# Will this change to a Trainium2 kernel pass its check?

The kernel runs 4 model parts in a row (deberta, fastc, griffin, zamba) on the 8 cores of one Trainium2 chip. It is written with Tile and Bass and kept as a source tree under src/, which a build step joins into one file. The check builds it, runs it in the instruction-level simulator with the race detector on, and compares the outputs with a reference. The source before the change passes.

## The change

~~~diff
--- a/src/common/warm.py
+++ b/src/common/warm.py
@@ -7,9 +7,11 @@
     k.nc.gpsimd.memset(k.sb("zeros", [128, N], BF)[:], 0.0)
 def keep(k, bank, count):
     on(k, k.ps(bank, [128, N], F32)[:], count)
-def follow(k, bank, tiles):
+def follow(k, bank, tiles, count=2):
     for tile in tiles:
-        k.nc.tensor.matmul(k.ps(bank, [128, 256], F32)[:], lhsT=k["ident32"][: tile.shape[0]], rhs=tile, start=True, stop=True)
+        ps = k.ps(bank, [128, 256], F32)
+        for _ in range(count):
+            k.nc.tensor.matmul(ps[:], lhsT=k["ident32"][: tile.shape[0]], rhs=tile, start=True, stop=True)
 def on(k, ps, count):
     for _ in range(count):
         k.nc.tensor.matmul(ps, lhsT=k["ident"][:], rhs=k["zeros"][:], start=True, stop=True)
--- a/src/griffin/mlp.py
+++ b/src/griffin/mlp.py
@@ -21,20 +21,23 @@
         k.nc.scalar.activation(out=gl[:], in_=t[:], func=AF.Gelu_apprx_tanh)
     def unit(self, m):
         self.k.nc.vector.tensor_tensor(out=self.hid[:, m, :], in0=self.ps[m, 1][:], in1=self.gl[m][:], op=ALU.mult)
-    def gated(self, first=lambda: None, second=lambda: None, third=lambda: None):
+    def gated(self, *between):
+        between = list(between)
+        def other():
+            if between:
+                between.pop(0)()
+        self.product(0, 0)
         self.product(0, 1)
+        other()
+        self.norm()
         self.gate(0)
-        self.product(1, 0)
-        first()
-        self.unit(0)
-        self.product(1, 1)
-        self.gate(1)
-        self.product(2, 0)
-        self.unit(1)
-        second()
-        self.product(2, 1)
-        third()
-        self.gate(2)
+        for m in (1, 2):
+            self.product(m, 0)
+            other()
+            self.unit(m - 1)
+            self.product(m, 1)
+            other()
+            self.gate(m)
         self.unit(2)
     def down(self):
         k, w, hid, part = self.k, self.k.stream.get("g_down"), self.hid, self.k.sb("g_part", [128, KD, HALF])
--- a/src/griffin/recurrent.py
+++ b/src/griffin/recurrent.py
@@ -22,11 +22,11 @@
     act(out=thr[1][both], in_=extra[both], func=AF.Tanh, bias=hb[both, 2:3], scale=0.5)
     act(out=keep[1][e], in_=thr[1][e], func=AF.Exp, bias=hc[e, 1:2], scale=hc[e, 1:2])
     act(out=thi[:], in_=i[:], func=AF.Tanh, bias=hb[:, 1:2], scale=0.5)
-    return keep, (thi, thr[1][f])
+    return keep, (thi, thr[1][f]), [thr[0][:], keep[0][:], thr[1][both], keep[1][e], thi[:]]
 def scan(k, half, sums, ucs, sides):
     nc, dve = k.nc, k.nc.vector
     part = (MAIN, EXT)
-    keep, thi = decay(k, sums)
+    keep, thi, made = decay(k, sums)
     q, iu, trail = ([k.sb("g_" + x, [128, HALF], F32) for _ in part] for x in ("q", "iu", "trail"))
     for i, n in enumerate(part):
         dve.scalar_tensor_tensor(out=q[i][:n], in0=keep[i][:n], scalar=-0.25, in1=keep[i][:n], op0=ALU.mult, op1=ALU.mult)
@@ -45,6 +45,6 @@
         ts = k.sb("g_ts", [128, HALF])
         dve.tensor_tensor(out=ts[:n], in0=trail[i][:n], in1=sides[i][:n], op=ALU.mult)
         sends.append(lambda post=post, ts=ts: post(k, "t", half, ts))
-    k.t["g_trails"], k.t["g_made"] = trail, [keep[0][:], keep[1][:EXT], thi[0][:], trail[0][:]]
+    k.t["g_trails"], k.t["g_made"] = trail, [*made, trail[0][:]]
     return sends
 
--- a/src/schedule.py
+++ b/src/schedule.py
@@ -82,6 +82,7 @@
     g_inproj.prepare(k)
     z_inputs.build_rest(k)
     k.idle(8, True)
+    warm.keep(k, 7, 4)
     g_inproj.residual(k)
     parts = [g_inproj.project(k, half) for half in range(2)]
     k.window.deliver(k["y1"][:])
@@ -101,14 +102,10 @@
         send()
     k.idle(7)
     k.t["g_hiddens"] = hiddens = [g_mlp.Hidden(k, half, banks) for banks in [Banks(k, [0, 1, 2, 3])] for half in range(2)]
-    hiddens[0].product(0, 0)
-    hiddens[0].norm()
-    squares = []
-    hiddens[0].gated(lambda: squares.append(g_output.project(k, 1)))
-    g_output.send_squares(k, 1, squares[0])
+    squares, nothing = [], lambda: None
+    hiddens[0].gated(nothing, lambda: squares.append(g_output.project(k, 1)), lambda: g_output.send_squares(k, 1, squares[0]))
     k.table(ROOT)
     hiddens[0].down()
-    hiddens[1].norm()
 def zamba(k):
     y2, y3 = [export.columns(k, 2, 2, 128, half) for half in range(2)], [export.tile(k, "y3_all", 256) for _ in range(2)]
     last = k["g_hiddens"][1]
@@ -116,8 +113,7 @@
     def block():
         g_mlp.finish(k, 0)
         squares.append(z_inproj.gather(k))
-    last.product(0, 0)
-    last.gated(second=block, third=lambda: z_inproj.send_squares(k, squares[0]))
+    last.gated(lambda: None, block, lambda: z_inproj.send_squares(k, squares[0]))
     k.table(ROOT)
     z_inproj.prepare(k)
     last.down()
~~~

## Review

The change moves norm and the hooks among the MLP products and adds warm-up matmuls, among them some on bank 7. In which order does src/schedule.py issue the griffin and zamba blocks?

~~~text
$ cat -n src/schedule.py | sed -n '60,139p'
60	    load_later_inputs(k)
61	    d_output.run(k)
62	    return d_mlp.run(k, lambda: f_inputs.build(k), lambda: f_inputs.turn(k))
63	def fastc(k, rest):
64	    y0 = export.rows(k, 0, 96, 768)
65	    f_qkv.expect(k, y0)
66	    def behind_norm():
67	        rest()
68	        z_inputs.patterns(k)
69	    f_ffn.first(k, lambda: build_griffin(k), behind_norm)
70	    f_qkv.run(k, lambda: build_zamba(k))
71	    f_attention.run(k)
72	    f_output.run(k)
73	    f_conv.run(k)
74	    export.store(k, 0, y0)
75	    z_inputs.fold_weights(k)
76	    k.t["y1_root"] = y1 = export.rows(k, 1, 96, 512)
77	    g_inproj.expect(k, y1)
78	    f_ffn.second(k, lambda: (g_inputs.fold_weights(k), k.table(ROOT)))
79	    f_tail.run(k)
80	def griffin(k):
81	    g_inproj.gather(k)
82	    g_inproj.prepare(k)
83	    z_inputs.build_rest(k)
84	    k.idle(8, True)
85	    g_inproj.residual(k)
86	    parts = [g_inproj.project(k, half) for half in range(2)]
87	    k.window.deliver(k["y1"][:])
88	    export.store(k, 1, k["y1_root"])
89	    k.idle(3)
90	    g_channels.expect(k, **z_inproj.destinations(k))
91	    k.table(AF.Exp)
92	    sums = [g_recurrent.gates(k, half, banks) for half, banks in enumerate(((0, 1, 2), (3, 6, 7)))]
93	    sends = [g_recurrent.scan(k, half, sums[half], *parts[half]) for half in range(1)]
94	    for send in sends[0]:
95	        send()
96	    sends.append(g_recurrent.scan(k, 1, sums[1], *parts[1]))
97	    k.table(ROOT)
98	    warm.follow(k, 3, k["g_made"])
99	    g_output.send_squares(k, 0, g_output.project(k, 0))
100	    for send in sends[1]:
101	        send()
102	    k.idle(7)
103	    k.t["g_hiddens"] = hiddens = [g_mlp.Hidden(k, half, banks) for banks in [Banks(k, [0, 1, 2, 3])] for half in range(2)]
104	    hiddens[0].product(0, 0)
105	    hiddens[0].norm()
106	    squares = []
107	    hiddens[0].gated(lambda: squares.append(g_output.project(k, 1)))
108	    g_output.send_squares(k, 1, squares[0])
109	    k.table(ROOT)
110	    hiddens[0].down()
111	    hiddens[1].norm()
112	def zamba(k):
113	    y2, y3 = [export.columns(k, 2, 2, 128, half) for half in range(2)], [export.tile(k, "y3_all", 256) for _ in range(2)]
114	    last = k["g_hiddens"][1]
115	    squares = []
116	    def block():
117	        g_mlp.finish(k, 0)
118	        squares.append(z_inproj.gather(k))
119	    last.product(0, 0)
120	    last.gated(second=block, third=lambda: z_inproj.send_squares(k, squares[0]))
121	    k.table(ROOT)
122	    z_inproj.prepare(k)
123	    last.down()
124	    k.idle(len(k.jobs))
125	    def behind(i):
126	        if i == 0:
127	            z_ssd.split_run(k)
128	            z_inproj.residual(k)
129	            k.stream.advance("z.proj", k["z_h"][0:1, 0, 0:16])
130	        if i == 3:
131	            z_output.expect(k, *y2, *y3)
132	            z_ssd.token_columns(k)
133	            k.window.deliver(g_mlp.rows(k, 0)[:])
134	            export.store(k, 2, y2[0])
135	    z_inproj.project(k, behind)
136	    z_ssd.scaled_values(k)
137	    z_ssd.products(k)
138	    z_ssd.spreads(k)
139	    z_ssd.fades(k)
~~~

Line 103 of src/schedule.py gives both Hidden objects one Banks object over banks 0 to 3. What do product, norm, gate and unit in src/griffin/mlp.py read and write?

~~~text
$ cat -n src/griffin/mlp.py | sed -n '1,56p'
1	from src.common import pipeline, rms
2	from src.common.kit import AF, ALU, BF, F32
3	from src.common.matmul import accumulate, add_up
4	from src.common.pipeline import Product
5	from src.griffin.config import D, EPS, HALF, KD, MH, TOKENS
6	N_BANK = 7
7	class Hidden:
8	    def __init__(self, k, half, banks):
9	        self.k, self.half, self.banks, self.ps, self.gl = k, half, banks, {}, {}
10	        self.hid = k.sb("g_hid", [128, MH, HALF])
11	    def product(self, m, up):
12	        k, w = self.k, self.k.stream.get("g_up" if up else "g_gate")
13	        ps = self.ps[m, up] = self.banks.take([128, HALF], F32)
14	        accumulate(k.nc, ps[:], [(w[:, f, m * 128 : (m + 1) * 128], k[f"g_hall{self.half}"][:, f, :]) for f in range(KD)])
15	    def norm(self):
16	        self.rb = self.k.t[f"g_rb{self.half}"] = rms.inverse(self.k, "g", N_BANK, self.k[f"g_ss{self.half}"], D, EPS)
17	    def gate(self, m):
18	        k, t = self.k, self.k.sb("g_t", [128, HALF], F32)
19	        gl = self.gl[m] = k.sb("g_gl", [128, HALF], F32)
20	        k.nc.vector.tensor_tensor(out=t[:], in0=self.ps[m, 0][:], in1=self.rb[:], op=ALU.mult)
21	        k.nc.scalar.activation(out=gl[:], in_=t[:], func=AF.Gelu_apprx_tanh)
22	    def unit(self, m):
23	        self.k.nc.vector.tensor_tensor(out=self.hid[:, m, :], in0=self.ps[m, 1][:], in1=self.gl[m][:], op=ALU.mult)
24	    def gated(self, first=lambda: None, second=lambda: None, third=lambda: None):
25	        self.product(0, 1)
26	        self.gate(0)
27	        self.product(1, 0)
28	        first()
29	        self.unit(0)
30	        self.product(1, 1)
31	        self.gate(1)
32	        self.product(2, 0)
33	        self.unit(1)
34	        second()
35	        self.product(2, 1)
36	        third()
37	        self.gate(2)
38	        self.unit(2)
39	    def down(self):
40	        k, w, hid, part = self.k, self.k.stream.get("g_down"), self.hid, self.k.sb("g_part", [128, KD, HALF])
41	        products = [Product([(w[:, m, f * 128 : (f + 1) * 128], hid[:, m, :]) for m in range(MH)], part[:, f, :]) for f in range(KD)]
42	        pipeline.run(k, f"g_down{self.half}", products, (4, 5, 6, 7), [w, hid, part], HALF)
43	        k.window.post(f"got{self.half}", part[:], rearrange="R p S t -> S p R t")
44	def finish(k, half):
45	    here = slice(half * HALF, (half + 1) * HALF)
46	    y2T = k["y2T"] if half else k.sb("y2T", [128, TOKENS])
47	    ps, y = k.ps(3 + half, [128, HALF], F32), k.sb("g_y", [128, HALF], F32)
48	    add_up(k, ps[:], k[f"g_got{half}"])
49	    k.nc.vector.tensor_tensor(out=y[:], in0=ps[:], in1=k[f"g_rb{half}"][:], op=ALU.mult)
50	    k.nc.vector.tensor_tensor(out=y2T[:, here], in0=y[:], in1=k["g_x1"][:, here], op=ALU.add)
51	def rows(k, half):
52	    ps, out = k.ps(6, [128, 2, 128], BF), k.sb("g_rows", [128, 2, 128])
53	    for a in range(2):
54	        k.nc.tensor.transpose(ps[:, a, :], k["y2T"][:, half * HALF + a * 128 : half * HALF + (a + 1) * 128], k["ident"][:])
55	    k.nc.vector.tensor_copy(out=out[:], in_=ps[:])
56	    return out
~~~

How do ps and sb resolve to memory in src/common/kit.py?

~~~text
$ cat -n src/common/kit.py | sed -n '1,36p'
1	from concourse import bass, mybir
2	from src.common.exchange import Window
3	BF, F32 = mybir.dt.bfloat16, mybir.dt.float32
4	AF, ALU = mybir.ActivationFunctionType, mybir.AluOpType
5	ROOT = AF.Abs_reciprocal_sqrt
6	ds = bass.ds
7	class Kit:
8	    def __init__(self, tc, ins, outs):
9	        self.tc, self.nc, self.outs = tc, tc.nc, outs
10	        self.ins = {n: h[tuple(slice(None) for _ in h.shape)] for n, h in ins.items()}
11	        self.t, self.owner = {}, {}
12	        self.ranks, self.jobs = {}, []
13	        self.arena = self.stream = self.window = self.counts = None
14	    def rank(self, engine):
15	        if engine not in self.ranks:
16	            self.ranks[engine] = getattr(self.nc, engine).partition_id()
17	        return self.ranks[engine]
18	    def sb(self, name, shape, dtype=BF):
19	        tile = self.arena.sb(name, shape, dtype)
20	        self.t[name] = self.owner[tile[:].tensor.name] = tile
21	        return tile
22	    def ps(self, bank, shape, dtype=F32):
23	        return self.arena.ps(bank, shape, dtype)
24	    def table(self, func):
25	        self.nc.scalar.activation(out=self.sb("spare", [128, 1], F32)[:], in_=self["neghalf"][:], func=func, scale=-1.0)
26	    def later(self, *jobs):
27	        self.jobs += jobs
28	    def idle(self, count, act_only=False):
29	        for _ in range(min(count, len(self.jobs))):
30	            self.jobs.pop(0)(act_only)
31	    def open(self, *roots, **dsts):
32	        if self.window:
33	            self.window.close()
34	        self.window = Window(self, dsts, roots)
35	    def __getitem__(self, name):
36	        return self.t[name]
~~~

src/common/kit.py forwards sb and ps to the arena. How does src/common/arena.py place names and banks?

~~~text
$ cat -n src/common/arena.py | sed -n '1,65p'
1	import random
2	from concourse import bass
3	SBUF_BYTES = 192 * 1024
4	BANK_BYTES = 2048
5	BANKS = 8
6	ALIGN = 32
7	TRIES = 400
8	class Span:
9	    def __init__(self, name, nbytes, first, last=None, copies=1):
10	        self.name, self.first, self.last, self.copies = name, first, last or first, copies
11	        self.nbytes = -(-nbytes // ALIGN) * ALIGN
12	def lay_out(spans, stages):
13	    at = {s: i for i, s in enumerate(stages)}
14	    named = {}
15	    for s in spans:
16	        one = named.setdefault(s.name, (s.nbytes, s.copies, []))
17	        assert one[:2] == (s.nbytes, s.copies) and at[s.first] <= at[s.last], s.name
18	        one[2].append((at[s.first], at[s.last]))
19	    def size(item):
20	        return item[1][0] * item[1][1]
21	    def life(item):
22	        return sum(b - a + 1 for a, b in item[1][2])
23	    seed = random.Random(1)
24	    for _ in range(TRIES):
25	        by_size, by_life, noise = seed.uniform(0.5, 2.5), seed.uniform(0, 3), seed.uniform(0, 1)
26	        order = sorted(named.items(), key=lambda x: -(size(x) ** by_size) * life(x) ** by_life * seed.uniform(1 - noise / 2, 1 + noise))
27	        plan, peak = place(order)
28	        if peak <= SBUF_BYTES:
29	            return plan
30	    use = [sum(size(item) for item in named.items() if any(a <= i <= b for a, b in item[1][2])) // 1024 for i in range(len(stages))]
31	    raise AssertionError(f"no plan fits: KB used by stage are {dict(zip(stages, use))}")
32	def place(items):
33	    placed, plan = [], {}
34	    for name, (nbytes, copies, lives) in items:
35	        size = nbytes * copies
36	        busy = sorted((o, o + n) for o, n, other in placed if any(x <= b and a <= y for a, b in lives for x, y in other))
37	        off = 0
38	        for lo, hi in busy:
39	            if off + size <= lo:
40	                break
41	            off = max(off, hi)
42	        placed.append((off, size, lives))
43	        plan[name] = (off, nbytes, copies)
44	    return plan, max(o + n for o, n, _ in placed)
45	class Arena:
46	    def __init__(self, tc, stack, spans, stages):
47	        self.plan = lay_out(spans, stages)
48	        self.turn = {}
49	        self.sbuf = stack.enter_context(tc.tile_pool(name="arena", bufs=1))
50	        self.psum = stack.enter_context(tc.tile_pool(name="banks", bufs=1, space=bass.MemoryType.PSUM))
51	    def sb(self, name, shape, dtype):
52	        off, nbytes, copies = self.plan[name]
53	        i = self.turn.get(name, 0)
54	        self.turn[name] = i + 1
55	        return self.sbuf.tile(shape, dtype, name=f"{name}_{i}", tag=f"{name}_{i}", offset=off + nbytes * (i % copies))
56	    def ps(self, bank, shape, dtype):
57	        i = self.turn["bank"] = self.turn.get("bank", 0) + 1
58	        return self.psum.tile(shape, dtype, name=f"ps{i}", tag=f"ps{i}", offset=bank * BANK_BYTES)
59	class Banks:
60	    def __init__(self, kit, banks, width=1):
61	        self.kit, self.banks, self.width, self.i = kit, banks, width, 0
62	    def take(self, shape, dtype):
63	        bank = self.banks[self.i % len(self.banks)]
64	        self.i += 1
65	        return self.kit.ps(bank, shape, dtype)
~~~

Hazards now open: A, finish writes bank 3 (3+half, half 0) between product(0,1) and unit(0) of the second Hidden; B, keep on bank 7. Banks.take gives half 1 product(0,1) the eighth turn, bank 3. The earlier lines do not show what Tile does with two live tiles on one bank. Which pages of docs describe pools, offsets, slot release and deadlock?

~~~text
$ grep -rnE 'deadlock|released|overlap|offset=' docs
(library or docs, not printed)
~~~

src/griffin/mlp.py shows finish taking bank 3 for half 0, and the grep put Tile offset rules in docs/trainium-docs/programming-models/02-tile.md from line 48. What do those lines say about reading an older tile after a newer one on the same bytes was written?

~~~text
$ cat -n docs/trainium-docs/programming-models/02-tile.md | sed -n '24,72p'
(library or docs, not printed)
~~~

02-tile.md says a first write on an offset tile waits for the last use of the earlier tile, so add_up of finish would wait for unit(0), emitted later. Does the kernel call manual_schedule, priority or similar, and where is zeros of src/common/warm.py given its stages?

~~~text
$ grep -rnE 'manual_schedule|schedul|priority|TileContext|warm\.|"zeros"|tile_critical|stages' src
src/main.py:1:from src import schedule
src/main.py:9:    schedule.run(tc, ins, outs)
src/deberta/inputs.py:43:        warm.keep(k, 3, 3)
src/deberta/attention.py:36:        warm.keep(k, 1, 2)
src/schedule.py:98:    warm.follow(k, 3, k["g_made"])
src/schedule.py:155:    warm.keep(k, 4, 6)
src/schedule.py:163:        spans = consts.spans(STAGES[0], STAGES[-1]) + warm.spans(STAGES[0], STAGES[-1]) + mlp.spans("d.mlp", "f.ffn2") + d_plan.spans() + f_plan.spans() + g_plan.spans() + z_plan.spans()
src/schedule.py:167:        stack.enter_context(tc.manual_schedule())
src/common/warm.py:5:    return [Span("zeros", 2 * N, first, last)]
src/common/warm.py:7:    k.nc.gpsimd.memset(k.sb("zeros", [128, N], BF)[:], 0.0)
src/common/warm.py:15:        k.nc.tensor.matmul(ps, lhsT=k["ident"][:], rhs=k["zeros"][:], start=True, stop=True)
src/common/arena.py:12:def lay_out(spans, stages):
src/common/arena.py:13:    at = {s: i for i, s in enumerate(stages)}
src/common/arena.py:30:    use = [sum(size(item) for item in named.items() if any(a <= i <= b for a, b in item[1][2])) // 1024 for i in range(len(stages))]
src/common/arena.py:31:    raise AssertionError(f"no plan fits: KB used by stage are {dict(zip(stages, use))}")
src/common/arena.py:46:    def __init__(self, tc, stack, spans, stages):
src/common/arena.py:47:        self.plan = lay_out(spans, stages)
src/common/stream.py:27:    def __init__(self, kit, loads, stages):
src/common/stream.py:29:        self.loads = sorted((load for load in loads if not load.aside), key=lambda load: (stages.index(load.when), not load.urgent))
src/common/stream.py:48:        with k.tc.tile_critical(name="load_" + load.name, done={(sem, DMA_DONE * len(pieces)): [tile]}):
src/common/stream.py:62:        with tc.tile_critical(name=self.name, done={(sem, DMA_DONE * len(self.moves)): [*tiles, *sources]}):
src/common/mlp.py:24:    with k.tc.tile_critical(name=b.name, done=done):
src/common/consts.py:13:    warm.build(k)
src/common/softmax.py:34:        with self.k.tc.tile_critical(name=name, done=done):
src/common/softmax.py:100:            inst = self.nc.tensor.matmul(self.banks[self.spare][:], lhsT=self.k["ident"][:], rhs=self.k["zeros"][:], start=True, stop=True)
src/common/pipeline.py:9:    with k.tc.tile_critical(name=name, done=done):
src/common/norms.py:14:    warm.keep(k, WARM_BANK, dummies)
src/fastc/attention.py:35:    tiles = [k[n] for n in ("f_kT", "f_va", "f_hall", "f_cols", "zeros")] + [*k["f_qTs"], out, *banks, k.stream.get("f_qkv")]
src/fastc/attention.py:44:    warm.keep(k, 3, 9)
src/fastc/qkv.py:62:    warm.keep(k, 3, WAIT)
~~~

The src lines bear on the order that Tile may choose. Where does docs/trainium-docs/programming-models/02-tile.md describe the scheduler, the priorities and the order in which instructions of one engine are emitted?

~~~text
$ grep -rnE 'schedul|priorit|program order|[Dd]eadlock' docs/trainium-docs/programming-models/02-tile.md
(library or docs, not printed)
~~~

The greps gave src/schedule.py line 167 as manual_schedule without engines, and 02-tile.md lines 182 to 208 on written order. Which sections of those lines state what happens when a slot is freed only by a later instruction of the same engine?

~~~text
$ cat -n docs/trainium-docs/programming-models/02-tile.md | sed -n '182,210p'
(library or docs, not printed)
~~~

02-tile.md names the written order as binding per engine inside the region. Does the region of src/schedule.py line 167 cover griffin and zamba, and do the spans of zeros reach from the first stage to the last?

~~~text
$ cat -n src/schedule.py | sed -n '140,172p'
140	    def link(h):
141	        if h < 2:
142	            z_ssd.links(k, *((0, 1), (1, 3))[h])
143	    z_inproj.gates(k, link)
144	    mixes = [z_ssd.mix(k, t) for t in range(2)]
145	    g_mlp.finish(k, 1)
146	    squares = [z_ssd.squares(k, t, ps) for t, (ps, _) in enumerate(mixes)]
147	    z_output.project(k, 0, mixes[0][1])
148	    for t in range(2):
149	        z_output.send_squares(k, t, squares[t])
150	    k.window.deliver(g_mlp.rows(k, 1)[:], 1)
151	    export.store(k, 2, y2[1], 256)
152	    k.table(ROOT)
153	    z_output.project(k, 1, mixes[1][1])
154	    z_output.residual_rows(k)
155	    warm.keep(k, 4, 6)
156	    for t in range(2):
157	        k.window.deliver(z_output.finish(k, t)[:], 2 + t)
158	        export.store(k, 3, y3[t], 128 * t)
159	    k.window.close()
160	def run(tc, ins, outs):
161	    k = Kit(tc, ins, outs)
162	    with ExitStack() as stack:
163	        spans = consts.spans(STAGES[0], STAGES[-1]) + warm.spans(STAGES[0], STAGES[-1]) + mlp.spans("d.mlp", "f.ffn2") + d_plan.spans() + f_plan.spans() + g_plan.spans() + z_plan.spans()
164	        loads = d_plan.loads(k.ins) + f_plan.loads(k.ins) + g_plan.loads(k) + z_plan.loads(k)
165	        k.arena = Arena(tc, stack, spans + [load.span() for load in loads], STAGES)
166	        k.stream, k.counts = Stream(k, loads, STAGES), CountSets(k)
167	        stack.enter_context(tc.manual_schedule())
168	        consts.build(k)
169	        load_inputs(k)
170	        fastc(k, deberta(k))
171	        griffin(k)
172	        zamba(k)
~~~

Hazard A needs the writer of the bank 3 tile of finish, which goes through add_up. Which engine does add_up in src/common/matmul.py use, and on which operands?

~~~text
$ cat -n src/common/matmul.py | sed -n '1,30p'
1	from src.common.kit import F32
2	from src.common.vectors import add_row
3	BANK = 512
4	def accumulate(nc, out, pairs):
5	    last = len(pairs) - 1
6	    for i, (lhsT, rhs) in enumerate(pairs):
7	        nc.tensor.matmul(out, lhsT=lhsT, rhs=rhs, start=i == 0, stop=i == last)
8	def wide(k, banks, n_m, n, weight, moving, n_k, evac):
9	    for m in range(n_m):
10	        ps = banks.take([128, n], F32)
11	        accumulate(k.nc, ps[:], [(weight(kt, m), moving(kt)) for kt in range(n_k)])
12	        evac(m, ps[:])
13	LAST = 8
14	def pieces(k, banks, n, width):
15	    return [(lo, k.ps(bank, [128, min(BANK, width - lo)], F32)[:n]) for bank, lo in zip(banks, range(0, width, BANK))]
16	def narrow(k, parts, stay, weight, n_k, rows=(), last=LAST):
17	    for i, (tile, q, at) in enumerate(rows):
18	        for lo, ps in parts:
19	            add_row(k, ps, (tile, q, at + lo), start=i == 0)
20	    def step(kt, lo, ps):
21	        k.nc.tensor.matmul(ps, lhsT=stay(kt), rhs=weight(kt)[:, lo : lo + ps.shape[1]], start=kt == 0 and not rows, stop=kt == n_k - 1)
22	    split = max(0, n_k - last)
23	    for kt in range(split):
24	        for lo, ps in parts:
25	            step(kt, lo, ps)
26	    for lo, ps in parts:
27	        for kt in range(split, n_k):
28	            step(kt, lo, ps)
29	def add_up(k, ps, got):
30	    accumulate(k.nc, ps, [(k["ident"][:], got[:, r, :]) for r in range(got.shape[1])])
~~~

Hazard B asks who holds bank 7 around the new keep, which stands among the g_inproj calls of src/schedule.py. Where do gather, prepare, residual and project of src/griffin/inproj.py use banks 6 and 7?

~~~text
$ cat -n src/griffin/inproj.py | sed -n '8,62p'
8	def expect(k, root):
9	    k.open(root, h=k.sb("g_h", [128, KB // 2, 2 * 768])[:], rs=k.sb("g_rs", [1, 768], F32)[:], **channels.channel_tiles(k, "u"))
10	def gather(k):
11	    nc, y1 = k.nc, k["y1"]
12	    y1T, sq, ss = k.sb("g_y1T", [128, KB // 2, OWN, 2]), k.sb("g_ysq", [OWN, BLOCK]), k.sb("ln_mv", [128, 2], F32)
13	    def evac(lo, ps):
14	        nc.vector.tensor_copy(out=y1T[:].rearrange("p k t j -> p k j t"), in_=ps[:].rearrange("p (k j) t -> p k j t", j=2))
15	    norms.turn(k, Banks(k, [6]), y1[:], KB, evac)
16	    k.window.post("h", y1T[:].rearrange("p k t j -> p k (t j)"), repeat="R p k f -> S p k (R f)")
17	    nc.scalar.activation(out=sq[:], in_=y1[:], func=AF.Square, accum_out=ss[:OWN, 0:1])
18	    rstd = norms.rstd_of(k, ss[:OWN, 0:1], OWN, EPS, 1.0 / BLOCK)
19	    ps, row = k.ps(7, [128, OWN], F32), k.sb("g_row", [1, OWN], F32)
20	    nc.tensor.matmul(ps[:1], lhsT=rstd, rhs=k["ident32"][:OWN, :OWN], start=True, stop=True)
21	    nc.vector.tensor_copy(out=row[:], in_=ps[:1])
22	    k.window.post("rs", row[:], repeat="R p t -> S p (R t)")
23	def spread(k, half):
24	    ps, rb = k.ps(6 + half, [128, HALF], F32), k.sb("g_rin", [128, HALF], F32)
25	    k.nc.tensor.matmul(ps[:], lhsT=k["ones32"][:1], rhs=k["g_rs"][:, half * HALF : (half + 1) * HALF], start=True, stop=True)
26	    k.nc.scalar.copy(out=rb[:], in_=ps[:])
27	    return rb[:]
28	def prepare(k):
29	    k.t["g_us"] = [k.sb("g_u", [128, TOKENS + PAD]) for _ in range(2)]
30	    cols = k["g_cols_"]
31	    for t, n, bias in ((k["g_us"][0], MAIN, cols.at("b_u")), (k["g_us"][1], EXT, cols.at("yu_e", part=slice(EXT, 2 * EXT)))):
32	        k.nc.vector.tensor_scalar(out=t[:n, :PAD], in0=bias.broadcast_to([n, PAD]), scalar1=-1.0, scalar2=None, op0=ALU.mult)
33	def residual(k):
34	    f = k.rank("gpsimd") % 4
35	    own = k["g_h"][:].rearrange("p k (t j) -> p k t j", j=2)[:, ds(f // 2, 1), :TOKENS, ds(f % 2, 1)]
36	    k.nc.gpsimd.tensor_copy(out=k.sb("g_x", [128, TOKENS])[:], in_=own)
37	def project(k, half):
38	    nc, cols, wf, h, u, cb = k.nc, k["g_cols_"], k["g_wf"], k["g_h"], k["g_us"], k["g_cb"]
39	    banks, first = Banks(k, [0, 1, 2, 3]), half * HALF
40	    rb = spread(k, half)
41	    def product(at, n):
42	        ps = banks.take([128, HALF], F32)
43	        accumulate(nc, ps[:n], [(wf[:, f, at : at + n], norms.pair_part(h, f, first, HALF)) for f in range(KB)])
44	        return ps
45	    here = slice(PAD + first, PAD + first + HALF)
46	    side, uc = ([k.sb(name, [128, HALF]) for _ in range(2)] for name in ("g_side", "g_uc"))
47	    pu = product(MAIN, MAIN)
48	    nc.vector.tensor_tensor(out=u[0][:, here], in0=pu[:], in1=rb, op=ALU.mult)
49	    pe = product(2 * MAIN, 2 * EXT)
50	    nc.vector.tensor_tensor(out=u[1][:EXT, here], in0=pe[EXT : 2 * EXT], in1=rb[EXT : 2 * EXT], op=ALU.mult)
51	    conv = Banks(k, [4, 5])
52	    for i, (diag, n, post) in enumerate((("g_diag", MAIN, channels.post_main), ("g_diag_e", EXT, channels.post_extra))):
53	        ps = conv.take([128, HALF], F32)
54	        convolve(k, ps[:n], k[diag][:], u[i][:n, first : first + HALF + PAD], HALF)
55	        nc.vector.tensor_scalar(out=uc[i][:n], in0=ps[:n], scalar1=cb[:n, i : i + 1], scalar2=None, op0=ALU.add)
56	        post(k, "u", half, uc[i])
57	    py = product(0, MAIN)
58	    for i, (ps, n, bias) in enumerate(((py, MAIN, cols.at("b_y")), (pe, EXT, cols.at("yu_e", part=slice(0, EXT))))):
59	        t = k.sb("g_ty", [128, HALF], F32)
60	        nc.vector.tensor_tensor(out=t[:n], in0=ps[:n], in1=rb[:n], op=ALU.mult)
61	        nc.scalar.activation(out=side[i][:n], in_=t[:n], func=AF.Gelu_apprx_tanh, bias=bias, scale=1.0)
62	    return uc, side
~~~

Hazard A comes to a cycle. What does the check report for the changed kernel?

## Verdict

1. The change makes gated call its second hook, block, after product(1, 0) and before unit(0); before, second ran after unit(1).
2. Both Hidden objects share Banks [0, 1, 2, 3] (src/schedule.py line 103). Half 0 takes six tiles, so product(0, 1) of half 1 is the eighth take: index 7 mod 4 is bank 3. Its last reader is the DVE multiply in unit(0) (src/griffin/mlp.py line 23).
3. block calls finish(k, 0), which takes bank 3 + 0 = 3 (line 47). Its PE add_up must wait for that last use (02-tile.md line 48). The DVE multiply of line 49 reads the add_up result and is written before unit(0).
4. src/schedule.py line 167 fixes the written order on every engine. DVE stands at line 49 waiting for PE, PE waits for unit(0), and unit(0) stands behind line 49 on DVE. 02-tile.md line 206 tells of a refused compile for a slot whose release comes only from a later instruction of the same engine; here the cycle runs over PE and DVE. Before, unit(0) preceded finish, so bank 3 was free.
5. keep on bank 7: zeros spans all stages (src/schedule.py line 163); the row of gather is copied out earlier and spread comes later in written order. Hazard B is closed.
6. The cycle of step 4 weighs most: deadlock at build.

Forecast: deadlock.

## The check

~~~text
tile_stack_deberta_fastc_griffin_zamba.py: 50 modules, 2083 lines
E   concourse.bass_interp.DeadlockException: Deadlock detected!
E   Tile ps174_4143 (needed by I-4145, InstMatmult from src/common/matmul.py:7) is waiting for a slot of tag 'ps174' (without tag= or offset=, a tile's tag is its name) of pool 'banks' (bufs=1); live tiles on the bytes of that tag's free slots: ps171_4116.
E   If tiles on the same bytes must be live at the same time, give one of them other bytes, for example with offset= or a larger ring window.
Core 0 deadlocked waiting for tile slot ps174_4143 (space=PSUM, bytes=262144, tag=Some("ps174_banks_100")) in I-4145
(cores stuck: [0]; every core's waits and its program are in check.log)
1 failed
~~~

## Finding the cause

The check refused the kernel in Tile's scheduler: ps174 of I-4145 waits for the bytes of ps171. Which instructions of check.log wait behind I-4145, and which one stands first on DVE?

~~~text
$ grep -rnE 'ps174|ps171|I-4145|I-4116|I-415[0-9]|I-414[0-9]' check.log
3:Core 0, ins I-4146, InstMatmult from src/common/matmul.py:7 deadlocked waiting for instruction I-4145, InstMatmult from src/common/matmul.py:7 to start in instruction I-4146
4:Core 0, ins I-4147, InstMatmult from src/common/matmul.py:7 deadlocked waiting for instruction I-4146, InstMatmult from src/common/matmul.py:7 to start in instruction I-4147
5:Core 0, ins I-4148, InstMatmult from src/common/matmul.py:7 deadlocked waiting for instruction I-4147, InstMatmult from src/common/matmul.py:7 to start in instruction I-4148
6:Core 0, ins I-4149, InstMatmult from src/common/matmul.py:7 deadlocked waiting for instruction I-4148, InstMatmult from src/common/matmul.py:7 to start in instruction I-4149
7:Core 0, ins I-4150, InstMatmult from src/common/matmul.py:7 deadlocked waiting for instruction I-4149, InstMatmult from src/common/matmul.py:7 to start in instruction I-4150
8:Core 0, ins I-4151, InstMatmult from src/common/matmul.py:7 deadlocked waiting for instruction I-4150, InstMatmult from src/common/matmul.py:7 to start in instruction I-4151
9:Core 0, ins I-4152, InstMatmult from src/common/matmul.py:7 deadlocked waiting for instruction I-4151, InstMatmult from src/common/matmul.py:7 to start in instruction I-4152
10:Core 0, ins I-4153, InstTensorTensor from src/griffin/mlp.py:52 deadlocked waiting for instruction I-4152, InstMatmult from src/common/matmul.py:7 to complete in instruction I-4153
11:Core 0, ins I-4154, InstTensorTensor from src/griffin/mlp.py:53 deadlocked waiting for instruction I-4153, InstTensorTensor from src/griffin/mlp.py:52 to complete in instruction I-4154
12:Core 0, ins I-4155, InstRemoteDMABroadcastHostgenTriggerAnt from src/common/exchange.py:26 deadlocked waiting for instruction I-4154, InstTensorTensor from src/griffin/mlp.py:53 to complete in instruction I-4155
13:Core 0, ins I-4156, InstRemoteWaitInc from src/common/exchange.py:27 deadlocked waiting for instruction I-4155, InstRemoteDMABroadcastHostgenTriggerAnt from src/common/exchange.py:26 to complete in instruction I-4156
14:Core 0, ins I-4158, InstTensorTensor from src/common/rms.py:9 deadlocked waiting for instruction I-4154, InstTensorTensor from src/griffin/mlp.py:53 to complete in instruction I-4158
15:Core 0, ins I-4159, InstTensorTensor from src/griffin/mlp.py:23 deadlocked waiting for instruction I-4158, InstTensorTensor from src/common/rms.py:9 to start in instruction I-4159
16:Core 0, ins I-4161, InstMatmult from src/common/matmul.py:7 deadlocked waiting for instruction I-4152, InstMatmult from src/common/matmul.py:7 to start in instruction I-4161
24:Core 0, ins I-4171, InstMatmult from src/common/rms.py:17 deadlocked waiting for instruction I-4158, InstTensorTensor from src/common/rms.py:9 to complete in instruction I-4171
27:Core 0, ins I-4172, InstTensorCopy from src/common/rms.py:18 deadlocked waiting for instruction I-4159, InstTensorTensor from src/griffin/mlp.py:23 to start in instruction I-4172
[cut]
~~~

Line 42 of src/griffin/mlp.py gives banks 4 to 7 to the down pipeline that runs on either side of finish(k, 0). What does src/common/counts.py record about those bank tiles for a later user of bank 4?

~~~text
$ cat -n src/common/counts.py | sed -n '1,24p'
1	SETS = 3
2	ENGINES = ("pe", "act", "dve", "pool")
3	class Counts:
4	    def __init__(self, kit, sems):
5	        self.nc, self.sems, self.at = kit.nc, sems, dict.fromkeys(ENGINES, 0)
6	        self.engines = {"pe": kit.nc.tensor, "act": kit.nc.scalar, "dve": kit.nc.vector, "pool": kit.nc.gpsimd}
7	    def tick(self, engine, inst):
8	        inst.then_inc(self.sems[engine], 1)
9	        self.at[engine] += 1
10	        return engine, self.at[engine]
11	    def wait(self, engine, mark):
12	        if mark is not None and mark[0] != engine:
13	            self.hold(engine, mark)
14	    def hold(self, engine, mark):
15	        self.engines[engine].wait_ge(self.sems[mark[0]], mark[1])
16	    def done(self, tiles):
17	        return {(self.sems[e], n): list(tiles) for e, n in self.at.items() if n}
18	class CountSets:
19	    def __init__(self, kit):
20	        self.kit, self.turn = kit, 0
21	        self.sets = [{e: kit.tc.alloc_semaphore(f"{e}{i}") for e in ENGINES} for i in range(SETS)]
22	    def take(self):
23	        self.turn += 1
24	        return Counts(self.kit, self.sets[self.turn % SETS])
~~~

check.log shows the cycle: I-4145 waits for ps171, I-4153 (DVE, finish) waits for I-4152, and I-4159 (unit) stands behind I-4158 on DVE. counts.done ties the pipeline tiles to the final counts. Does the check pass with finish on bank 4, outside the product banks?

The message says that ps174, needed by I-4145, waits for the bytes of ps171. ps174 is the bank 3 tile of finish(k, 0), and ps171 is product(0, 1) of the second Hidden, the eighth take from Banks [0, 1, 2, 3]. In check.log the DVE multiply I-4153 of finish waits for I-4152, the last add_up matmul; I-4158 waits for I-4154; and I-4159, the multiply of unit (src/griffin/mlp.py line 23), which last reads ps171, waits for I-4158 to start, since manual_schedule keeps the written order. The cycle is closed. The last.gated line of zamba in src/schedule.py set it off: with the new gated it runs block before unit(0), where the old code ran it after unit(1).

~~~diff
--- a/src/griffin/mlp.py
+++ b/src/griffin/mlp.py
@@ -47,7 +47,7 @@
 def finish(k, half):
     here = slice(half * HALF, (half + 1) * HALF)
     y2T = k["y2T"] if half else k.sb("y2T", [128, TOKENS])
-    ps, y = k.ps(3 + half, [128, HALF], F32), k.sb("g_y", [128, HALF], F32)
+    ps, y = k.ps(4, [128, HALF], F32), k.sb("g_y", [128, HALF], F32)
     add_up(k, ps[:], k[f"g_got{half}"])
     k.nc.vector.tensor_tensor(out=y[:], in0=ps[:], in1=k[f"g_rb{half}"][:], op=ALU.mult)
     k.nc.vector.tensor_tensor(out=y2T[:, here], in0=y[:], in1=k["g_x1"][:, here], op=ALU.add)
~~~

The check likely passes. Bank 4 last held a tile of the first down pipeline, whose evacuations are written before finish(k, 0) and do not depend on unit(0) of the second Hidden. The second finish already used bank 4, so its placement stays as it was.

~~~text
tile_stack_deberta_fastc_griffin_zamba.py: 50 modules, 2083 lines
Relative error of output 0 in the simulator: 3.491e-03
Relative error of output 1 in the simulator: 4.755e-03
Relative error of output 2 in the simulator: 7.027e-03
Relative error of output 3 in the simulator: 8.076e-03
1 passed
~~~

## Why

In the changed kernel, gated runs block between product(1, 0) and unit(0) of the second Hidden. There finish(k, 0) in src/griffin/mlp.py takes ps174 on bank 3, while ps171, product(0, 1), still awaits its read by unit(0). The add_up matmul I-4145 on PE waits for those bytes; the DVE multiply I-4153 of finish waits for the last add_up matmul, I-4154 for I-4153, I-4158 for I-4154, and unit(0), I-4159, for I-4158 to start. Tile's scheduler refused the build. The patch moved only the bank of finish(k, 0), from 3 to 4, and the check passed.

In these runs, finish(k, 0) written before unit(0) failed on the bank that unit(0) still had to read and held on bank 4; in the source before, written after unit(0), it held on bank 3.

Read before the verdict: src/schedule.py:60-139, src/griffin/mlp.py:1-56, src/common/kit.py:1-36, src/common/arena.py:1-65, docs/trainium-docs/programming-models/02-tile.md:24-72, docs/trainium-docs/programming-models/02-tile.md:182-210, src/schedule.py:140-172, src/common/matmul.py:1-30, src/griffin/inproj.py:8-62.
